# Will this change to a Trainium2 kernel pass its check?

The kernel runs 3 model parts in a row (loftr, wavlm, wan) on the 8 cores of one Trainium2 chip. It is written with Tile and Bass and kept as a source tree under src/, which a build step joins into one file. The check builds it, runs it in the instruction-level simulator with the race detector on, and compares the outputs with a reference. The source before the change passes.

## The change

~~~diff
--- a/src/common/attend.py
+++ b/src/common/attend.py
@@ -1,7 +1,7 @@
 from concourse import mybir
 from src.common import softmax
 BF16 = mybir.dt.bfloat16
-def weights(h, k, *, score, banks, p, pT, neg, total, turn_banks):
+def weights(h, k, *, score, banks, p, pT, neg, total, turn_banks, extra=lambda: 0):
     nc, pe, act, dve = h.nc, h.pe, h.act, h.dve
     scored = []
     for b, bank in enumerate(banks):
@@ -24,7 +24,9 @@
     maxima(1)
     ready = [normal(0)]
     maxima(2)
-    ready += [normal(1), normal(2)]
+    ready.append(normal(1))
+    made = extra()
+    ready.append(normal(2))
     for part, bank in enumerate(turn_banks):
         view = bank[:, 0:384].bitcast(BF16)
         for i in range(3):
@@ -37,5 +39,5 @@
         lane, copy = (act, nc.scalar.copy) if part else (dve, nc.vector.tensor_copy)
         lane.wait(pe, turned)
         done[part] = (lane, lane.up(copy(pT[:, part * 6 : part * 6 + 6, :], view.rearrange("p (a t) -> p a t", t=128))))
-    return done
+    return done, made
 
--- a/src/common/stream.py
+++ b/src/common/stream.py
@@ -8,8 +8,8 @@
         self.turn = 0
         self.at = {}
     @contextmanager
-    def block(self, h, name, gate=None, small=None):
-        with h.section(name, [*self.ring, *([small] if small else [])]):
+    def block(self, h, name, gate=None, small=()):
+        with h.section(name, [*self.ring, *small]):
             if gate is not None:
                 sp = self.tc.nc.sync
                 h.sp.up(sp.keepalive_nop([sp.lower_ap(gate[:])]))
--- a/src/schedule.py
+++ b/src/schedule.py
@@ -21,7 +21,7 @@
     arena = Arena(nc)
     h = Hands(tc)
     s = Stream(tc)
-    s.small, s.rows, s.late, s.v = (Lane(tc, None, n) for n in ("small", "rows", "late", "v"))
+    s.small, s.rows, s.late, s.bias = (Lane(tc, None, n) for n in ("small", "rows", "late", "bias"))
     k = arena.plan(consts.ROWS)
     l, w, n = arena.plan(loftr_plan.ROWS), arena.plan(wavlm_plan.ROWS), arena.plan(wan_plan.ROWS)
     ins = {name: v[:] for name, v in ins.items()}
@@ -30,7 +30,7 @@
     y0_all = nc.dram_tensor("y0_all", [8, 80, 768], BF16)
     y1_all = nc.dram_tensor("y1_all", [8, 64, 768], BF16)
     loftr.opening(h, s, k, l, ins)
-    with s.block(h, "stream_loftr", small=s.late):
+    with s.block(h, "stream_loftr", small=[s.late]):
         wan_loads.mem_rows(s, n, ins)
         wan_loads.cross_columns(s, n, ins)
         wan_loads.bias_rows(s.late, nc.sync, n, ins)
@@ -43,13 +43,12 @@
     exchange.scatter(tc, (l["l_pab"][:, :], l["l_pre"][:, :]), pattern=exchange.ROWS)
     loftr.inside(h, k, l)
     wan.mem_columns(h, k, n)
-    with s.block(h, "stream_wavlm", gate=l["l_pab"], small=s.late):
+    with s.block(h, "stream_wavlm", gate=l["l_pab"], small=[s.late, s.bias]):
         loftr_front.later_loads(s, l, ins, ("mdown",))
-        wavlm_loads.bias_loads(s.late, nc.sync, w, ins)
+        wavlm_loads.bias_loads(s.bias, nc.sync, w, ins)
         wavlm_loads.loads(s, w, ins, ("k", "v", "q"))
         wavlm_loads.small_loads(h, s.late, nc.sync, k, w, ins)
         wan_loads.vector_rows(h, s.late, nc.sync, k["rows2"], ins)
-        wan_loads.slot_columns(h, s, n, ins)
     loftr.closing(h, k, l, n)
     with s.block(h, "stream_wavlm_o"):
         wavlm_loads.loads(s, w, ins, ("o",))
@@ -58,15 +57,15 @@
     loftr.rows_out(h, k, l)
     wavlm.vector_table(h, k, w)
     wan.keep_warm(h, k, 10)
-    exchange.quiet_gather(
-        tc, n["n_kv2g"][:, :, :, :, :].rearrange("p t a r c -> p (t a) r c"), flat(n["n_kvs2"], "p t a c -> p (t a) c"),
-        "R p j c -> S p j R c", w["w_vg"][:, :, :])
     wavlm.attention(h, k, w, l["l_y"], l["l_y"][:, :, 0:NA])
-    with s.block(h, "stream_mod", gate=w["w_vg"], small=s.late):
+    with s.block(h, "stream_mod", gate=w["w_vg"], small=[s.late]):
         wavlm_loads.ffn_loads(s, w, ins)
         wan_loads.mod_columns(s, n, ins, 0)
         wan_loads.mod_columns(s, n, ins, 1)
         wan_loads.late_small(h, s.late, nc.sync, n, ins)
+    exchange.quiet_gather(
+        tc, n["n_kv2g"][:, :, :, :, :].rearrange("p t a r c -> p (t a) r c"), flat(n["n_kvs2"], "p t a c -> p (t a) c"),
+        "R p j c -> S p j R c", w["w_vg"][:, :, :])
     exchange.gather(tc, *((flat(w[f"w_xg{c}"]), flat3(w[f"w_nb{c}"])) for c in range(2)))
     wan.cond(h, k, n)
     wan.modulation(h, k, n)
@@ -74,28 +73,29 @@
     exchange.gather(tc, (n["n_modg"][:, :].rearrange("p (r c) -> p r c", r=8), n["n_msend"][:, :]), stream="mod")
     exchange.quiet_gather(tc, y0_all[:, :, :], l["l_ynat"][:, :], "R p f -> S R p f", w["w_xg1"][:, :, :, :])
     with s.block(h, "stream_slots", gate=w["w_xg1"]):
-        wan_loads.square(s, n, ins, "cq", range(0, 3))
+        wan_loads.slot_columns(h, s, n, ins)
+        wan_loads.square(s, n, ins, "cq", range(0, 1))
     wavlm.feed_forward(h, k, w)
     exchange.scatter(tc, *((flat(w[f"w_parts{c}"]), flat(w[f"w_part{c}"])) for c in range(2)))
     wan.spread(h, k, n)
     wan.fold(h, n, range(0, 3))
     wan.keep_warm(h, k, 8)
     with s.block(h, "stream_o", gate=w["w_parts1"]):
-        wan_loads.square(s, n, ins, "cq", range(3, 4))
+        wan_loads.square(s, n, ins, "cq", range(1, 2))
     wavlm.finish(h, k, w)
     wan.input_norm(h, k, n, w)
     exchange.gather(tc, (flat(n["n_ng"]), flat3(n["n_wn"])))
     wan.fold(h, n, range(3, 6))
     wan.keep_warm(h, k, 12)
     with s.block(h, "stream_cq", gate=n["n_ng"]):
-        wan_loads.square(s, n, ins, "o", range(0, 2))
+        wan_loads.square(s, n, ins, "cq", range(2, 4))
     wan.queries_keys(h, k, n)
     exchange.gather(tc, (n["n_sg"][:, :], n["n_srow"][:, :]), pattern="R p f -> S (R p) f")
     wan.values_rope(h, k, n)
     wan.keep_warm(h, k, 6, bank=5)
     with s.block(h, "stream_co", gate=n["n_sg"]):
-        wan_loads.square(s, n, ins, "o", range(2, 4))
-        wan_loads.square(s, n, ins, "co", range(0, 3))
+        wan_loads.square(s, n, ins, "o", range(0, 4))
+        wan_loads.square(s, n, ins, "co", range(0, 1))
     wan.self_attention(h, k, n)
     exchange.scatter(tc, (flat(n["n_recv"]), flat(n["n_send"])))
     wan.normal_keys(h, k, n)
@@ -104,7 +104,7 @@
     wan.zeros(h, n)
     wavlm.rows_out(h, k, w)
     with s.block(h, "stream_last", gate=n["n_recv"]):
-        wan_loads.square(s, n, ins, "co", range(3, 4))
+        wan_loads.square(s, n, ins, "co", range(1, 4))
     wan.token_stages(h, k, n, w)
     with s.block(h, "stream_ffn"):
         wan_loads.feed_forward(s, n, ins)
--- a/src/wan/plan.py
+++ b/src/wan/plan.py
@@ -16,7 +16,7 @@
     ("n_memT", [128, 12, 256], BF16, "W2", 27648),
     ("n_junk", [128, 1536], BF16, "AC", 33472),
     ("n_junk32", [128, 2, 3, 128], F32, "W2", 30720),
-    ("n_kvs2", [128, 2, 2, 192], BF16, "AC", 31232),
+    ("n_kvs2", [128, 2, 2, 192], BF16, "W1", 18432),
     ("n_kv2g", [128, 2, 2, 8, 192], BF16, "WM", 0),
     ("n_k2T", [128, 12, 256], BF16, "WM", 12288),
     ("n_modg", [128, 72], F32, "CK", 15456),
--- a/src/wan/tokens.py
+++ b/src/wan/tokens.py
@@ -72,7 +72,7 @@
                 start=hh == 0, stop=hh == 1, skip_group_check=True,
             )
         return ins
-    done = attend.weights(
+    done, _ = attend.weights(
         h, k, score=score, banks=h.bank[0:3], p=t["n_p2"], pT=t["n_pT2"], neg=t["n_neg"], total=t["n_tot"], turn_banks=h.bank[3:5]
     )
     for part in range(2):
--- a/src/wavlm/attend.py
+++ b/src/wavlm/attend.py
@@ -5,22 +5,23 @@
 def window_attention(h, k, t):
     nc, pe, act, dve = h.nc, h.pe, h.act, h.dve
     first = (h.me(nc.tensor) // 4) * 4
-    mine = h.me(nc.gpsimd) // 4
+    mine = h.me(nc.vector) // 4
     vg = t["w_vg"][:, :, :].rearrange("p (w a b) f -> p w a b f", w=2, a=2)
-    for b in range(2):
-        ins = nc.gpsimd.tensor_copy(t["w_vn"][b * 64 : b * 64 + 64, :, :], vg[:, mine, :, b, :])
-    values = h.pool.up(ins)
-    h.pool.holds(t["w_vn"], t["w_vg"], at=values)
+    def window_values():
+        for b in range(2):
+            ins = nc.vector.tensor_copy(t["w_vn"][b * 64 : b * 64 + 64, :, :], vg[:, mine, :, b, :])
+        return dve.up(ins)
     def score(pair, out):
         nc.tensor.matmul(out, lhsT=k["flip"][:, :], rhs=t["w_pos"][:, pair, :], start=True, stop=False, skip_group_check=True)
         return nc.tensor.matmul(
             out, lhsT=t["w_qbd"][:, pair, :, :], rhs=t["w_kg"][:, bass.ds(first, 4), pair, :], start=False, stop=True,
             skip_group_check=True,
         )
-    done = attend.weights(
-        h, k, score=score, banks=h.bank[0:3], p=t["w_p"], pT=t["w_pT"], neg=t["w_neg"], total=t["w_sum"], turn_banks=h.bank[3:5],
+    done, values = attend.weights(
+        h, k, extra=window_values, score=score, banks=h.bank[0:3], p=t["w_p"], pT=t["w_pT"], neg=t["w_neg"], total=t["w_sum"], turn_banks=h.bank[3:5],
     )
-    pe.wait(h.pool, values)
+    pe.wait(dve, values)
+    dve.holds(t["w_vg"], at=values)
     for part in range(2):
         bank = h.bank[part]
         pe.wait(*done[part])
~~~

## Review

The change moves a gather, moves n_kvs2 to row W1 at 18432, reassigns lanes late and bias, and moves window value copies to the vector engine. What order of calls and blocks does src/schedule.py print before the change?

~~~text
$ cat -n src/schedule.py | sed -n '1,80p'
1	from src.common import consts, exchange
2	from src.common.arena import Arena, BF16
3	from src.common.lanes import Hands, Lane
4	from src.common.stream import Stream
5	from src.loftr import front as loftr_front
6	from src.loftr import layer as loftr
7	from src.loftr import plan as loftr_plan
8	from src.loftr.config import NA, NB
9	from src.wan import layer as wan
10	from src.wan import loads as wan_loads
11	from src.wan import plan as wan_plan
12	from src.wavlm import layer as wavlm
13	from src.wavlm import plan as wavlm_plan
14	from src.wavlm import qkv as wavlm_loads
15	def flat(t, pattern="p a b c -> p a (b c)"):
16	    return t[:, :, :, :].rearrange(pattern)
17	def flat3(t):
18	    return t[:, :, :].rearrange("p a b -> p (a b)")
19	def run(tc, ins, outs):
20	    nc = tc.nc
21	    arena = Arena(nc)
22	    h = Hands(tc)
23	    s = Stream(tc)
24	    s.small, s.rows, s.late, s.v = (Lane(tc, None, n) for n in ("small", "rows", "late", "v"))
25	    k = arena.plan(consts.ROWS)
26	    l, w, n = arena.plan(loftr_plan.ROWS), arena.plan(wavlm_plan.ROWS), arena.plan(wan_plan.ROWS)
27	    ins = {name: v[:] for name, v in ins.items()}
28	    ins["table"] = nc.inline_tensor(consts.table_data(), name="table_in")[:, :]
29	    ins["percore"] = nc.inline_tensor(consts.per_core_data().reshape(8 * 128, consts.PER_CORE), name="percore_in")[:, :]
30	    y0_all = nc.dram_tensor("y0_all", [8, 80, 768], BF16)
31	    y1_all = nc.dram_tensor("y1_all", [8, 64, 768], BF16)
32	    loftr.opening(h, s, k, l, ins)
33	    with s.block(h, "stream_loftr", small=s.late):
34	        wan_loads.mem_rows(s, n, ins)
35	        wan_loads.cross_columns(s, n, ins)
36	        wan_loads.bias_rows(s.late, nc.sync, n, ins)
37	    wavlm.zeros(h, k, w)
38	    exchange.scatter(tc, (l["l_got"][:, :], l["l_send"][:, :]), pattern=exchange.ROWS)
39	    with s.block(h, "stream_loftr_o", gate=l["l_got"]):
40	        loftr_front.later_loads(s, l, ins, ("o", "mup"))
41	    loftr.queries(h, k, l)
42	    loftr.prefix(h, k, l)
43	    exchange.scatter(tc, (l["l_pab"][:, :], l["l_pre"][:, :]), pattern=exchange.ROWS)
44	    loftr.inside(h, k, l)
45	    wan.mem_columns(h, k, n)
46	    with s.block(h, "stream_wavlm", gate=l["l_pab"], small=s.late):
47	        loftr_front.later_loads(s, l, ins, ("mdown",))
48	        wavlm_loads.bias_loads(s.late, nc.sync, w, ins)
49	        wavlm_loads.loads(s, w, ins, ("k", "v", "q"))
50	        wavlm_loads.small_loads(h, s.late, nc.sync, k, w, ins)
51	        wan_loads.vector_rows(h, s.late, nc.sync, k["rows2"], ins)
52	        wan_loads.slot_columns(h, s, n, ins)
53	    loftr.closing(h, k, l, n)
54	    with s.block(h, "stream_wavlm_o"):
55	        wavlm_loads.loads(s, w, ins, ("o",))
56	    wavlm.project(h, s, k, w, l["l_y"], l["l_y"][:, :, 0:NA])
57	    exchange.gather(tc, (flat(w["w_kg"]), flat3(w["w_ks"])), (w["w_vg"][:, :, :], w["w_vs"][:, :]))
58	    loftr.rows_out(h, k, l)
59	    wavlm.vector_table(h, k, w)
60	    wan.keep_warm(h, k, 10)
61	    exchange.quiet_gather(
62	        tc, n["n_kv2g"][:, :, :, :, :].rearrange("p t a r c -> p (t a) r c"), flat(n["n_kvs2"], "p t a c -> p (t a) c"),
63	        "R p j c -> S p j R c", w["w_vg"][:, :, :])
64	    wavlm.attention(h, k, w, l["l_y"], l["l_y"][:, :, 0:NA])
65	    with s.block(h, "stream_mod", gate=w["w_vg"], small=s.late):
66	        wavlm_loads.ffn_loads(s, w, ins)
67	        wan_loads.mod_columns(s, n, ins, 0)
68	        wan_loads.mod_columns(s, n, ins, 1)
69	        wan_loads.late_small(h, s.late, nc.sync, n, ins)
70	    exchange.gather(tc, *((flat(w[f"w_xg{c}"]), flat3(w[f"w_nb{c}"])) for c in range(2)))
71	    wan.cond(h, k, n)
72	    wan.modulation(h, k, n)
73	    wan.rope_tables(h, k, n)
74	    exchange.gather(tc, (n["n_modg"][:, :].rearrange("p (r c) -> p r c", r=8), n["n_msend"][:, :]), stream="mod")
75	    exchange.quiet_gather(tc, y0_all[:, :, :], l["l_ynat"][:, :], "R p f -> S R p f", w["w_xg1"][:, :, :, :])
76	    with s.block(h, "stream_slots", gate=w["w_xg1"]):
77	        wan_loads.square(s, n, ins, "cq", range(0, 3))
78	    wavlm.feed_forward(h, k, w)
79	    exchange.scatter(tc, *((flat(w[f"w_parts{c}"]), flat(w[f"w_part{c}"])) for c in range(2)))
80	    wan.spread(h, k, n)
~~~

The lines gave the order: the quiet_gather of n_kv2g at 61 precedes wavlm.attention at 64 and block stream_mod at 65. Where across src/ are s.v, s.late, s.bias, s.small, stream slots, and the tiles n_kvs2, n_kv2g, w_vg and w_vn used?

~~~text
$ grep -rnE 's\.v\b|s\.late|s\.bias|s\.small|n_kvs2|n_kv2g|w_vg|w_vn|slot_columns|bias_loads|window_attention|quiet_gather' src
src/wan/tokens.py:84:                v = t["n_kv2g"][:, rt, 1, :, :].rearrange("p r c -> p (r c)")
src/wan/layer.py:37:        h.pe.holds(t["n_kv2g"], k["ident"], *h.bank[0:3])
src/wan/crosskv.py:36:        lane.holds(t["n_kvs2"], at=lane.up(copy(t["n_kvs2"][:, tt, :, :], bank[:, 0:384].rearrange("p (a c) -> p a c", a=2))))
src/wan/crosskv.py:38:    return t["n_kv2g"][:, tt, 0, :, :].rearrange("p r c -> p (r c)")
src/wan/plan.py:19:    ("n_kvs2", [128, 2, 2, 192], BF16, "AC", 31232),
src/wan/plan.py:20:    ("n_kv2g", [128, 2, 2, 8, 192], BF16, "WM", 0),
src/wan/loads.py:33:def slot_columns(h, s, t, ins):
src/wavlm/layer.py:27:        attend.window_attention(h, k, t)
src/wavlm/plan.py:15:    ("w_vn", [128, 2, 768], BF16, "WF", 4608),
src/wavlm/plan.py:16:    ("w_vg", [64, 8, 768], BF16, "AC", 0),
src/wavlm/attend.py:5:def window_attention(h, k, t):
src/wavlm/attend.py:9:    vg = t["w_vg"][:, :, :].rearrange("p (w a b) f -> p w a b f", w=2, a=2)
src/wavlm/attend.py:11:        ins = nc.gpsimd.tensor_copy(t["w_vn"][b * 64 : b * 64 + 64, :, :], vg[:, mine, :, b, :])
src/wavlm/attend.py:13:    h.pool.holds(t["w_vn"], t["w_vg"], at=values)
src/wavlm/attend.py:31:                    bank[:, i * 128 : (i + 1) * 128], lhsT=t["w_vn"][:, rt, pair * 128 : (pair + 1) * 128],
src/wavlm/qkv.py:12:def bias_loads(lane, engine, t, ins):
src/schedule.py:24:    s.small, s.rows, s.late, s.v = (Lane(tc, None, n) for n in ("small", "rows", "late", "v"))
src/schedule.py:33:    with s.block(h, "stream_loftr", small=s.late):
src/schedule.py:36:        wan_loads.bias_rows(s.late, nc.sync, n, ins)
src/schedule.py:46:    with s.block(h, "stream_wavlm", gate=l["l_pab"], small=s.late):
src/schedule.py:48:        wavlm_loads.bias_loads(s.late, nc.sync, w, ins)
src/schedule.py:50:        wavlm_loads.small_loads(h, s.late, nc.sync, k, w, ins)
src/schedule.py:51:        wan_loads.vector_rows(h, s.late, nc.sync, k["rows2"], ins)
src/schedule.py:52:        wan_loads.slot_columns(h, s, n, ins)
src/schedule.py:57:    exchange.gather(tc, (flat(w["w_kg"]), flat3(w["w_ks"])), (w["w_vg"][:, :, :], w["w_vs"][:, :]))
src/schedule.py:61:    exchange.quiet_gather(
src/schedule.py:62:        tc, n["n_kv2g"][:, :, :, :, :].rearrange("p t a r c -> p (t a) r c"), flat(n["n_kvs2"], "p t a c -> p (t a) c"),
src/schedule.py:63:        "R p j c -> S p j R c", w["w_vg"][:, :, :])
src/schedule.py:65:    with s.block(h, "stream_mod", gate=w["w_vg"], small=s.late):
src/schedule.py:69:        wan_loads.late_small(h, s.late, nc.sync, n, ins)
src/schedule.py:75:    exchange.quiet_gather(tc, y0_all[:, :, :], l["l_ynat"][:, :], "R p f -> S R p f", w["w_xg1"][:, :, :, :])
src/schedule.py:112:    exchange.quiet_gather(tc, y1_all[:, :, :], w["w_ynat"][:, :], "R p f -> S R p f", n["n_hg3"][:, :, :, :])
src/common/exchange.py:12:def quiet_gather(tc, dst, src, pattern, after):
src/loftr/layer.py:10:    with h.section("loftr_front", [*s.ring, s.small, s.rows]):
src/loftr/front.py:20:    for lane, vectors in ((s.rows, (("g_a", 0), ("b_a", 6))), (s.small, (("g_m", 12), ("b_m", 18)))):
src/loftr/front.py:25:        s.small.up(nc.scalar.dma_start(out=t["l_bias"][0 : vec.shape[0], i, :], in_=vec), 16)
src/loftr/front.py:26:    s.small.up(nc.scalar.dma_start(out=t["l_bv"][0:1, :], in_=ins["loftr_b_v"].unsqueeze(0)), 16)
src/loftr/front.py:27:    s.small.holds(t["l_bias"], t["l_bv"], t["l_vrows"])
src/loftr/front.py:73:    pe.wait(s.small, s.small.n)
~~~

How do Lane, wait, up, holds and section in src/common/lanes.py work?

~~~text
$ cat -n src/common/lanes.py | sed -n '1,80p'
1	from contextlib import contextmanager
2	LN_EXP, GELU = "natural_log_exp_and_others", "gelu_apprx_tanh_and_others"
3	class Lane:
4	    def __init__(self, tc, engine, name):
5	        self.e, self.sem, self.n, self.held = engine, tc.alloc_semaphore(name), 0, []
6	    def up(self, ins, by=1):
7	        ins.then_inc(self.sem, by)
8	        self.n += by
9	        return self.n
10	    def then(self, ins):
11	        self.wait(self, self.up(ins))
12	        return self.n
13	    def wait(self, lane, count):
14	        if count:
15	            self.e.wait_ge(lane.sem, count)
16	    def holds(self, *tensors, at=None):
17	        self.held.append((at, [t[:] for t in tensors]))
18	class Hands:
19	    def __init__(self, tc):
20	        self.tc, self.nc = tc, tc.nc
21	        nc = tc.nc
22	        self.pe, self.act, self.dve, self.pool = (
23	            Lane(tc, e, n) for e, n in ((nc.tensor, "pe"), (nc.scalar, "act"), (nc.vector, "dve"), (nc.gpsimd, "pool"))
24	        )
25	        self.sp = Lane(tc, nc.sync, "sp")
26	        self.lanes = [self.pe, self.act, self.dve, self.pool, self.sp]
27	        self._me = {}
28	        self.bank = [nc.alloc_psum_tensor(f"bank{i}", [128, 512]) for i in range(8)]
29	    def me(self, engine):
30	        key = str(engine.engine)
31	        if key not in self._me:
32	            self._me[key] = engine.partition_id()
33	        return self._me[key]
34	    def table(self, name):
35	        self.nc.scalar.preload_act_table_set(name)
36	    @contextmanager
37	    def section(self, name, extra=()):
38	        done = {}
39	        lanes = [*self.lanes, *extra]
40	        for lane in lanes:
41	            lane.n, lane.held = 0, []
42	        with self.tc.tile_critical(name=name, done=done):
43	            yield
44	            for lane in lanes:
45	                assert lane.n or not lane.held, f"{name}: {lane.sem} holds tensors but never counts"
46	                if lane.n:
47	                    done[(lane.sem, lane.n)] = []
48	                for at, tensors in lane.held:
49	                    done.setdefault((lane.sem, at or lane.n), []).extend(tensors)
~~~

How does src/common/exchange.py build quiet_gather, gather and scatter?

~~~text
$ cat -n src/common/exchange.py | sed -n '1,80p'
1	ALL = [list(range(8))]
2	GATHER, SCATTER, ROWS = "R p f -> S p R f", "R p S f -> S p R f", "R (S p) f -> S (R p) f"
3	def _sends(tc, pairs, stream=None, **how):
4	    with tc.collective(replica_groups=ALL, shared_outs=[dst for dst, _ in pairs], sems=len(pairs), stream=stream) as cc:
5	        incs = [cc.remote_dma_broadcast_einops(dst, src, remote_sem=got, **how) for got, (dst, src) in zip(cc.sems, pairs)]
6	        for got, inc, (dst, _) in zip(cc.sems, incs, pairs):
7	            cc.wait_inc(got, inc, acquire=[dst])
8	def gather(tc, *pairs, pattern=GATHER, stream=None):
9	    _sends(tc, pairs, stream=stream, repeat=pattern)
10	def scatter(tc, *pairs, pattern=SCATTER):
11	    _sends(tc, pairs, rearrange=pattern)
12	def quiet_gather(tc, dst, src, pattern, after):
13	    pool = tc.nc.gpsimd
14	    gate = pool.keepalive_nop([pool.lower_ap(after)])
15	    with tc.issue_after(gate.ins):
16	        _sends(tc, [(dst, src)], stream="quiet", repeat=pattern)
~~~

Which tiles of src/wan/plan.py share row W1 at 18432 with the new place of n_kvs2?

~~~text
$ cat -n src/wan/plan.py | sed -n '1,80p'
1	from src.common.arena import BF16, F32
2	ROWS = [
3	    ("n_wmod", [128, 12, 1152], BF16, "W1", 36864),
4	    *((f"n_wo{q}", [128, 3, 1536], BF16, "W1", 9216 * q) for q in range(4)),
5	    *((f"n_wcq{q}", [128, 3, 1536], BF16, "W1", 36864 + 9216 * q) for q in range(4)),
6	    *((f"n_wco{q}", [128, 3, 1536], BF16, "W2", 9216 * q) for q in range(4)),
7	    ("n_wup", [128, 12, 560], BF16, "W1", 0),
8	    ("n_wdown", [112, 5, 1536], BF16, "W1", 13440),
9	    *((f"n_hg{c}", [128, 8, 3, 64], BF16, "W1", 36864 + 3072 * c) for c in range(4)),
10	    *((f"n_part{c}", [128, 8, 3, 64], BF16, "W1", 49152 + 3072 * c) for c in range(4)),
11	    *((f"n_parts{c}", [128, 8, 3, 64], BF16, "W1", 61440 + 3072 * c) for c in range(4)),
12	    ("n_raw", [128, 12, 3, 256], BF16, "W1", 0),
13	    ("n_wckv", [128, 12, 384], BF16, "WM", 18432),
14	    ("n_wf", [128, 6, 6, 128], BF16, "WF", 0),
15	    ("n_mem", [128, 2, 1536], BF16, "W2", 36864),
16	    ("n_memT", [128, 12, 256], BF16, "W2", 27648),
17	    ("n_junk", [128, 1536], BF16, "AC", 33472),
18	    ("n_junk32", [128, 2, 3, 128], F32, "W2", 30720),
19	    ("n_kvs2", [128, 2, 2, 192], BF16, "AC", 31232),
20	    ("n_kv2g", [128, 2, 2, 8, 192], BF16, "WM", 0),
21	    ("n_k2T", [128, 12, 256], BF16, "WM", 12288),
22	    ("n_modg", [128, 72], F32, "CK", 15456),
23	    ("n_mods", [128, 72], F32, "CK", 15744),
24	    ("n_sc", [128, 12], BF16, "CK", 16032),
25	    ("n_mod0", [128, 12], BF16, "CK", 16064),
26	    ("n_bslot", [128, 8], F32, "CK", 16096),
27	    ("n_btmp", [128, 6], F32, "CK", 16320),
28	    ("n_msend", [128, 9], F32, "CK", 16160),
29	    ("n_gg", [128, 12], F32, "CK", 16224),
30	    ("n_r2", [128, 2], F32, "CK", 16288),
31	    ("n_bias", [12, 4, 128], BF16, "CK", 7264),
32	    ("n_bckv", [1, 384], BF16, "CK", 5152),
33	    ("n_wn", [128, 6, 64], BF16, "AC", 29888),
34	    ("n_ng", [128, 8, 6, 64], BF16, "W2", 18432),
35	    ("n_csn", [128, 12, 64], BF16, "W1", 64512),
36	    ("n_dup", [128, 12, 128], BF16, "W2", 24576),
37	    ("n_cs", [128, 2, 768], BF16, "WM", 24576),
38	    ("n_kq", [128, 1792], BF16, "AC", 0),
39	    ("n_rot", [128, 1792], BF16, "AC", 3584),
40	    ("n_sqr", [128, 2, 512], BF16, "AC", 7168),
41	    ("n_t1", [128, 2, 512], BF16, "AC", 9216),
42	    ("n_t2", [128, 2, 512], BF16, "AC", 33472),
43	    ("n_rk", [128, 512], F32, "AC", 11264),
44	    ("n_p", [128, 3, 512], BF16, "AC", 13312),
45	    ("n_v", [128, 4, 256], BF16, "AC", 16384),
46	    ("n_pT", [128, 4, 768], BF16, "WM", 18432),
47	    ("n_srow", [1, 1024], BF16, "AC", 25280),
48	    ("n_sg", [8, 1024], BF16, "AC", 31424),
49	    ("n_neg", [128, 6], F32, "AC", 23296),
50	    ("n_tot", [128, 6], F32, "AC", 23328),
51	    ("n_rq", [128, 6], F32, "AC", 23360),
52	    ("n_send", [128, 8, 2, 64], BF16, "AC", 18432),
53	    ("n_recv", [128, 8, 2, 64], BF16, "AC", 20480),
54	    ("n_mixB", [128, 4, 64], BF16, "AC", 22784),
55	    ("n_x2", [128, 12, 64], F32, "W2", 36864),
56	    ("n_x2b", [128, 12, 64], BF16, "W2", 39936),
57	    ("n_x3", [128, 12, 64], F32, "W2", 41472),
58	    ("n_x3b", [128, 12, 64], BF16, "W2", 44544),
59	    ("n_q2p", [128, 6, 4, 64], BF16, "AC", 0),
60	    ("n_p2", [128, 6, 256], BF16, "AC", 3072),
61	    ("n_pT2", [128, 12, 128], BF16, "AC", 6144),
62	    ("n_cmix", [128, 12, 64], BF16, "AC", 9216),
63	    ("n_c", [128, 12, 64], F32, "AC", 10752),
64	    ("n_sq", [128, 12, 64], BF16, "AC", 13824),
65	    ("n_n", [128, 12, 64], BF16, "AC", 15360),
66	    *((f"n_h3{c}", [128, 3, 64], BF16, "AC", 16896 + 384 * c) for c in range(4)),
67	    ("n_rs", [128, 64], F32, "AC", 22528),
68	    ("n_hid", [112, 5, 512], BF16, "WM", 18432),
69	    ("n_y", [128, 12, 64], BF16, "AC", 0),
70	    ("n_ynat", [128, 768], BF16, "AC", 3072),
71	    ("n_yall", [128, 8, 768], BF16, "WM", 0),
72	]
~~~

From src/wan/plan.py the new n_kvs2 spans W1 bytes 18432 to 19968. Which tiles of src/wavlm/plan.py lie in row W1 there, and where do w_vg and w_vn lie?

~~~text
$ cat -n src/wavlm/plan.py | sed -n '1,70p'
1	from src.common.arena import BF16, F32
2	ROWS = [
3	    ("w_wk", [128, 6, 768], BF16, "W2", 0),
4	    ("w_wv", [128, 6, 768], BF16, "W2", 9216),
5	    ("w_wq", [128, 6, 768], BF16, "W2", 18432),
6	    ("w_wo", [128, 6, 768], BF16, "W2", 27648),
7	    ("w_wup", [128, 6, 384], BF16, "W2", 36864),
8	    ("w_wdown", [128, 3, 768], BF16, "W2", 41472),
9	    ("w_bias", [6, 5, 128], BF16, "CK", 10336),
10	    ("w_bv", [1, 768], BF16, "CK", 11616),
11	    ("w_mixT", [128, 6, 64], BF16, "CK", 13152),
12	    ("w_vs", [64, 768], BF16, "CK", 13920),
13	    ("w_pos", [128, 6, 256], BF16, "WF", 0),
14	    ("w_qbd", [128, 6, 2, 64], BF16, "WF", 3072),
15	    ("w_vn", [128, 2, 768], BF16, "WF", 4608),
16	    ("w_vg", [64, 8, 768], BF16, "AC", 0),
17	    ("w_kg", [128, 8, 6, 64], BF16, "AC", 12288),
18	    ("w_ks", [128, 6, 64], BF16, "AC", 18432),
19	    ("w_neg", [128, 6], F32, "AC", 19200),
20	    ("w_sum", [128, 6], F32, "AC", 19232),
21	    ("w_x1", [128, 6, 64], F32, "AC", 19456),
22	    ("w_x1b", [128, 6, 64], BF16, "AC", 20992),
23	    ("w_rs", [128, 64], F32, "AC", 21760),
24	    ("w_sq", [128, 6, 64], BF16, "AC", 22016),
25	    ("w_p", [128, 6, 256], BF16, "AC", 25280),
26	    ("w_pT", [128, 12, 128], BF16, "AC", 28352),
27	    ("w_c", [128, 6, 64], F32, "AC", 31424),
28	    ("w_n", [128, 6, 64], F32, "AC", 32960),
29	    *((f"w_nb{c}", [128, 3, 64], BF16, "AC", 34496 + 384 * c) for c in range(2)),
30	    ("w_hid", [128, 3, 512], BF16, "AC", 35264),
31	    *((f"w_xg{c}", [128, 8, 3, 64], BF16, "W2", 3072 * c) for c in range(2)),
32	    *((f"w_part{c}", [128, 8, 3, 64], BF16, "W2", 6144 + 3072 * c) for c in range(2)),
33	    *((f"w_parts{c}", [128, 8, 3, 64], BF16, "W2", 12288 + 3072 * c) for c in range(2)),
34	    ("w_x2", [128, 6, 64], F32, "AC", 25280),
35	    ("w_x2b", [128, 6, 64], BF16, "AC", 26816),
36	    ("w_y", [128, 6, 64], BF16, "AC", 27584),
37	    ("w_ynat", [64, 768], BF16, "AC", 28352),
38	]
~~~

Which loftr tiles lie in row W1 or in the rows of the moved loads?

~~~text
$ grep -rnE '"(W1|W2|WM|WF|AC|CK)"' src/loftr/plan.py
3:    ("l_wk", [128, 6, 768], BF16, "W1", 0),
4:    ("l_wv", [128, 6, 768], BF16, "W1", 9216),
5:    ("l_wq", [128, 6, 768], BF16, "W1", 18432),
6:    ("l_wo", [128, 6, 768], BF16, "W1", 27648),
7:    ("l_wup", [128, 6, 1536], BF16, "W1", 36864),
8:    ("l_wdown", [128, 12, 768], BF16, "W1", 55296),
9:    ("l_bias", [12, 5, 128], BF16, "CK", 7264),
10:    ("l_bv", [1, 768], BF16, "CK", 8544),
11:    ("l_vrows", [128, 128], BF16, "CK", 10080),
12:    ("l_xrow", [80, 768], BF16, "AC", 1856),
13:    ("l_xT", [128, 6, 80], BF16, "AC", 3392),
14:    ("l_c", [128, 6, 80], F32, "AC", 4352),
15:    ("l_sq", [128, 6, 80], BF16, "AC", 6272),
16:    ("l_rs", [128, 80], F32, "AC", 7232),
17:    ("l_n", [128, 6, 80], BF16, "AC", 7552),
18:    ("l_h", [128, 6, 80], BF16, "AC", 8512),
19:    ("l_kT", [128, 6, 80], BF16, "AC", 9472),
20:    ("l_e1", [128, 480], F32, "AC", 10432),
21:    ("l_e2", [128, 480], F32, "AC", 12352),
22:    ("l_qa", [128, 12, 128], BF16, "WM", 0),
23:    ("l_qb", [128, 12, 128], BF16, "WM", 3072),
24:    ("l_v1", [80, 12, 65], BF16, "AC", 16192),
25:    ("l_knat", [80, 768], BF16, "AC", 17760),
26:    ("l_send", [128, 780], BF16, "AC", 19296),
27:    ("l_got", [128, 780], BF16, "AC", 26496),
28:    ("l_pre", [128, 780], BF16, "AC", 28064),
29:    ("l_pab", [128, 780], BF16, "AC", 29632),
30:    ("l_sm", [80, 12, 128], BF16, "WM", 6144),
31:    ("l_x1", [128, 6, 80], F32, "AC", 36864),
32:    ("l_mix", [80, 768], BF16, "AC", 10432),
33:    ("l_mixT", [128, 6, 80], BF16, "AC", 12352),
34:    ("l_x1b", [128, 6, 80], BF16, "AC", 17760),
35:    ("l_hid", [128, 12, 80], BF16, "AC", 20864),
36:    ("l_y", [128, 6, 80], BF16, "AC", 22784),
37:    ("l_ynat", [80, 768], BF16, "AC", 23744),
~~~

The grep showed crosskv writes n_kvs2 at line 36 and hands n_kv2g out at line 38. Which lane and position write n_kvs2?

~~~text
$ cat -n src/wan/crosskv.py | sed -n '1,60p'
1	import math
2	from concourse import mybir
3	from src.common import norms
4	from src.wan.config import D, EPS, G_CK, G_CQ
5	ALU, ACT = mybir.AluOpType, mybir.ActivationFunctionType
6	BF16 = mybir.dt.bfloat16
7	def turn_mem(h, k, t, banks):
8	    nc, pe, act, dve = h.nc, h.pe, h.act, h.dve
9	    for b, bank in enumerate(banks):
10	        view = bank[:, :].bitcast(BF16)
11	        for i in range(4):
12	            for tt in range(2):
13	                at = i * 256 + tt * 128
14	                src = t["n_mem"][:, tt, (b * 4 + i) * 128 : (b * 4 + i) * 128 + 128]
15	                ins = nc.tensor.transpose(view[:, at : at + 128], src, k["ident"][:, :])
16	        turned = pe.up(ins)
17	        lane, copy = (act, nc.scalar.copy) if b % 2 else (dve, nc.vector.tensor_copy)
18	        lane.wait(pe, turned)
19	        have = lane.up(copy(t["n_memT"][:, b * 4 : b * 4 + 4, :], view.rearrange("p (k r) -> p k r", r=256)))
20	        pe.wait(lane, have)
21	def project(h, k, t, banks):
22	    nc, pe = h.nc, h.pe
23	    counts = []
24	    for tt, bank in enumerate(banks):
25	        out = bank[:, 0:384]
26	        nc.tensor.matmul(out, lhsT=k["ones"][0:1, :], rhs=t["n_bckv"][0:1, :], start=True, stop=False)
27	        for kk in range(12):
28	            ins = nc.tensor.matmul(out, lhsT=t["n_memT"][:, kk, tt * 128 : tt * 128 + 128], rhs=t["n_wckv"][:, kk, :], start=False, stop=kk == 11)
29	        counts.append(pe.up(ins))
30	    return counts
31	def store(h, t, banks, counts):
32	    nc, act, dve = h.nc, h.act, h.dve
33	    for tt, bank in enumerate(banks):
34	        lane, copy = (act, nc.scalar.copy) if tt else (dve, nc.vector.tensor_copy)
35	        lane.wait(h.pe, counts[tt])
36	        lane.holds(t["n_kvs2"], at=lane.up(copy(t["n_kvs2"][:, tt, :, :], bank[:, 0:384].rearrange("p (a c) -> p a c", a=2))))
37	def _rows(t, tt):
38	    return t["n_kv2g"][:, tt, 0, :, :].rearrange("p r c -> p (r c)")
39	def normal_keys(h, k, t):
40	    nc, act, dve = h.nc, h.act, h.dve
41	    vecs = k["vecs2"]
42	    nc.vector.tensor_tensor(t["n_gg"][:, :], vecs[:, G_CQ : G_CQ + 12], vecs[:, G_CK : G_CK + 12], ALU.mult)
43	    for tt in range(2):
44	        act.then(nc.scalar.activation(t["n_junk"][:, :], _rows(t, tt), ACT.Square, accum_out=t["n_r2"][:, tt : tt + 1]))
45	    dve.wait(act, norms.rsqrt(h, t["n_r2"][:, :], t["n_r2"][:, :], 1.0 / D, EPS))
46	    for tt in range(2):
47	        ins = nc.vector.tensor_scalar(_rows(t, tt), _rows(t, tt), t["n_r2"][:, tt : tt + 1], None, ALU.mult)
48	    dve.up(ins)
49	def turn_keys(h, k, t, banks):
50	    nc, pe, act, dve = h.nc, h.pe, h.act, h.dve
51	    for b, bank in enumerate(banks):
52	        view = bank[:, :].bitcast(BF16)
53	        for i in range(4):
54	            head = b * 4 + i
55	            for tt in range(2):
56	                src = _rows(t, tt)[:, head * 128 : head * 128 + 128]
57	                ins = nc.tensor.transpose(view[:, i * 256 + tt * 128 : i * 256 + tt * 128 + 128], src, k["ident"][:, :])
58	        turned = pe.up(ins)
59	        lane = act if b % 2 else dve
60	        lane.wait(pe, turned)
~~~

The grep showed window_attention is called from src/wavlm/layer.py line 27. In which sections do the wavlm stages run?

~~~text
$ cat -n src/wavlm/layer.py | sed -n '1,80p'
1	from src.common import ffn, vectors
2	from src.common.lanes import GELU, LN_EXP
3	from src.wan.config import ROWS_USED
4	from src.wavlm import attend, close, qkv
5	from src.wavlm.config import B_UP, FF_TILES, KT
6	def _names(t, *names):
7	    return [t["w_" + n] for n in names]
8	def project(h, s, k, t, src, view):
9	    with h.section("wavlm_qkv"):
10	        qkv.project(h, s, k, t, view)
11	        h.pe.holds(src, *_names(t, "wk", "wv", "wq", "bias", "bv"), k["pick64"], k["ones"], *h.bank[2:6])
12	        h.act.holds(t["w_qbd"], *h.bank[2:6])
13	        h.dve.holds(t["w_qbd"], *h.bank[2:6])
14	def vector_table(h, k, t):
15	    with h.section("vectors"):
16	        vectors.turn(h, k["vecs2"], k["rows2"], 0, ROWS_USED, k["ident"], h.bank[7])
17	        h.pe.holds(k["rows2"], k["ident"], h.bank[7])
18	        h.dve.holds(k["vecs2"], h.bank[7])
19	def zeros(h, k, t):
20	    with h.section("wavlm_zeros"):
21	        h.nc.gpsimd.memset(k["rows2"][:, :], 0.0)
22	        h.pool.up(h.nc.gpsimd.memset(t["w_qbd"][:, :, :, :], 0.0))
23	        h.pool.holds(t["w_qbd"], k["rows2"])
24	def attention(h, k, t, src, view):
25	    with h.section("wavlm_attend"):
26	        used = [*h.bank[0:5], *h.bank[6:8]]
27	        attend.window_attention(h, k, t)
28	        close.project(h, k, t, view)
29	        h.table(GELU)
30	        h.pe.holds(*_names(t, "kg", "qbd", "pos", "p", "vn", "pT", "mixT", "wo", "bias", "x1b", "sq"), *used)
31	        h.pe.holds(*(k[n] for n in ("ident", "flip", "pick64", "ones")))
32	        h.act.holds(*_names(t, "p", "pT", "neg", "sum", "mixT", "x1", "x1b", "c", "sq", "rs", "n"), k["vecs2"], *used)
33	        h.dve.holds(*_names(t, "p", "pT", "neg", "sum", "vn", "mixT", "x1", "c", "rs", "n"), src, k["vecs2"], *used)
34	def feed_forward(h, k, t):
35	    with h.section("wavlm_ffn"):
36	        bias = k["vecs2"][:, B_UP : B_UP + FF_TILES]
37	        x = _names(t, "xg0", "xg1")
38	        have = ffn.up(h, x=x, w=t["w_wup"], bias=bias, hid=t["w_hid"], tiles=FF_TILES, rows=128, banks=h.bank)
39	        h.table(LN_EXP)
40	        ffn.down(h, hid=t["w_hid"], w=t["w_wdown"], part=_names(t, "part0", "part1"), tiles=FF_TILES, rows=128, banks=h.bank, have=have, reuse=FF_TILES)
41	        h.pe.holds(*x, *_names(t, "wup", "wdown", "hid"), *h.bank)
42	        h.act.holds(t["w_hid"], k["vecs2"], *h.bank)
43	        h.dve.holds(*h.bank)
44	def finish(h, k, t):
45	    with h.section("wavlm_finish"):
46	        used = [h.bank[2], *h.bank[6:8]]
47	        close.finish(h, k, t)
48	        h.pe.holds(*_names(t, "parts0", "parts1", "bias", "x2b", "sq"), k["pick64"], k["ident"], k["ones"], *used)
49	        h.dve.holds(*_names(t, "x2", "n", "c", "rs", "y"), k["vecs2"], *used)
50	        h.act.holds(*_names(t, "x2", "x2b", "c", "sq", "rs", "y"), k["vecs2"], *used)
51	def rows_out(h, k, t):
52	    with h.section("wavlm_rows"):
53	        close.token_major(h, k, t)
54	        h.pe.holds(t["w_y"], k["ident"], h.bank[3])
55	        h.act.holds(t["w_ynat"], h.bank[3])
~~~

The diff adds an extra step between normal(1) and normal(2) in src/common/attend.py. Which counts does ready hold, and which waits read them?

~~~text
$ cat -n src/common/attend.py | sed -n '1,50p'
1	from concourse import mybir
2	from src.common import softmax
3	BF16 = mybir.dt.bfloat16
4	def weights(h, k, *, score, banks, p, pT, neg, total, turn_banks):
5	    nc, pe, act, dve = h.nc, h.pe, h.act, h.dve
6	    scored = []
7	    for b, bank in enumerate(banks):
8	        for i in range(2):
9	            ins = score(2 * b + i, bank[:, i * 256 : (i + 1) * 256])
10	        scored.append(pe.up(ins))
11	    done = {}
12	    exps = {}
13	    def maxima(b):
14	        dve.wait(pe, scored[b])
15	        top = softmax.row_max(h, banks[b][:, :].rearrange("p (a r) -> p a r", a=2), neg[:, 2 * b : 2 * b + 2])
16	        act.wait(dve, top)
17	        for pair in (2 * b, 2 * b + 1):
18	            src = banks[b][:, (pair % 2) * 256 : (pair % 2) * 256 + 256]
19	            exps[pair] = softmax.row_exp(h, src, p[:, pair, :], neg[:, pair : pair + 1], total[:, pair : pair + 1])
20	    def normal(b):
21	        dve.wait(act, exps[2 * b + 1])
22	        return softmax.divide(h, p, total, slice(2 * b, 2 * b + 2))
23	    maxima(0)
24	    maxima(1)
25	    ready = [normal(0)]
26	    maxima(2)
27	    ready += [normal(1), normal(2)]
28	    for part, bank in enumerate(turn_banks):
29	        view = bank[:, 0:384].bitcast(BF16)
30	        for i in range(3):
31	            pair = part * 3 + i
32	            pe.wait(dve, ready[pair // 2])
33	            for rt in range(2):
34	                at = (i * 2 + rt) * 128
35	                ins = nc.tensor.transpose(view[:, at : at + 128], p[:, pair, rt * 128 : (rt + 1) * 128], k["ident"][:, :])
36	        turned = pe.up(ins)
37	        lane, copy = (act, nc.scalar.copy) if part else (dve, nc.vector.tensor_copy)
38	        lane.wait(pe, turned)
39	        done[part] = (lane, lane.up(copy(pT[:, part * 6 : part * 6 + 6, :], view.rearrange("p (a t) -> p a t", t=128))))
40	    return done
~~~

The schedule calls loftr.closing with n, while l_wq lies at W1 18432. Which loftr section calls crosskv.store, and which sections read and hold l_wq?

~~~text
$ grep -rnE 'crosskv|with h.section|"wq"|l_wq|wq|_names|\.holds|^def ' src/loftr
src/loftr/layer.py:5:from src.wan import crosskv
src/loftr/layer.py:6:def _names(t, *names):
src/loftr/layer.py:8:def opening(h, s, k, t, ins):
src/loftr/layer.py:10:    with h.section("loftr_front", [*s.ring, s.small, s.rows]):
src/loftr/layer.py:34:        h.pe.holds(*_names(t, "xrow", "kT", "knat", "v1", "h", "wk", "wv", "bias", "bv", "vrows"), *used)
src/loftr/layer.py:35:        h.pe.holds(*(k[n] for n in ("ident", "ones", "pick80")))
src/loftr/layer.py:36:        h.dve.holds(*_names(t, "xT", "c", "sq", "rs", "n", "h", "kT", "e1", "v1", "send"), *used)
src/loftr/layer.py:37:        h.dve.holds(*(k[n] for n in ("ident", "ones", "vecs")))
src/loftr/layer.py:38:        h.act.holds(*_names(t, "c", "sq", "e1", "v1", "knat", "send", "n", "h"), k["vecs"], *used)
src/loftr/layer.py:39:        h.pool.holds(*_names(t, "qa", "qb", "sm"), *(k[n] for n in ("flip", "swap", "causal", "pick80", "pick64", "earlier", "every", "percore", "cols", "table", "eye")))
src/loftr/layer.py:40:def queries(h, k, t):
src/loftr/layer.py:41:    with h.section("loftr_queries"):
src/loftr/layer.py:44:        h.pe.holds(*_names(t, "wq", "h", "bias"), k["ident"], k["pick80"], h.bank[6], h.bank[3])
src/loftr/layer.py:45:        h.act.holds(t["l_e2"])
src/loftr/layer.py:46:        h.dve.holds(*_names(t, "e2", "qa", "qb"), h.bank[6])
src/loftr/layer.py:47:def inside(h, k, t):
src/loftr/layer.py:48:    with h.section("loftr_inside"):
src/loftr/layer.py:51:        h.pe.holds(*_names(t, "kT", "qa", "qb", "vrows"), k["ident"], *h.bank[4:7])
src/loftr/layer.py:52:        h.dve.holds(t["l_sm"], k["causal"], k["vecs"], *h.bank[4:7])
src/loftr/layer.py:53:def prefix(h, k, t):
src/loftr/layer.py:54:    with h.section("loftr_prefix"):
src/loftr/layer.py:56:        h.pe.holds(t["l_got"], k["earlier"], k["every"], *h.bank[0:2])
src/loftr/layer.py:57:        h.act.holds(t["l_pre"], h.bank[0])
src/loftr/layer.py:58:        h.dve.holds(t["l_pre"], h.bank[1])
src/loftr/layer.py:59:def closing(h, k, t, n):
src/loftr/layer.py:60:    with h.section("loftr_close"):
src/loftr/layer.py:65:        have = close.second_norm(h, k, t, x1b, lambda: counts.extend(crosskv.project(h, k, n, banks)))
src/loftr/layer.py:67:        crosskv.store(h, n, banks, counts)
src/loftr/layer.py:68:        h.pe.holds(n["n_memT"], n["n_wckv"], n["n_bckv"], at=counts[1])
src/loftr/layer.py:70:        h.pe.holds(*_names(t, "sm", "v1", "qa", "qb", "pab", "mix", "mixT", "x1b", "sq", "h", "hid", "wo", "wup", "wdown", "bias"), *h.bank)
src/loftr/layer.py:71:        h.pe.holds(*(k[n] for n in ("ident", "ones", "pick80")))
src/loftr/layer.py:72:        h.dve.holds(*_names(t, "rs", "mix", "x1", "xT", "c", "sq", "n", "h", "y"), k["vecs"], *h.bank)
src/loftr/layer.py:73:        h.act.holds(*_names(t, "mixT", "x1", "x1b", "c", "sq", "hid", "n", "h"), k["vecs"], *h.bank)
src/loftr/layer.py:74:def rows_out(h, k, t):
src/loftr/layer.py:75:    with h.section("loftr_rows"):
src/loftr/layer.py:77:        h.pe.holds(t["l_y"], k["ident"], h.bank[1])
src/loftr/layer.py:78:        h.act.holds(t["l_ynat"], h.bank[1])
src/loftr/close.py:7:def project(h, k, t, mixed):
src/loftr/close.py:16:def second_norm(h, k, t, x1b, between):
src/loftr/close.py:24:def feed_forward(h, k, t, have):
(57 lines in all)
~~~

The vector copies enter between normal(1) and normal(2) and the count of ready must follow. What do row_max, row_exp and divide in the softmax file count and wait for?

~~~text
$ grep -rnE . src/common/softmax.py
1:from concourse import mybir
2:ALU, ACT = mybir.AluOpType, mybir.ActivationFunctionType
3:AX = mybir.AxisListType
4:def row_max(h, scores, neg):
5:    return h.dve.up(h.nc.vector.tensor_reduce(neg, scores, AX.X, ALU.max, negate=True))
6:def row_exp(h, scores, p, neg, total, scale=1.0):
7:    return h.act.up(h.nc.scalar.activation(p, scores, ACT.Exp, bias=neg, scale=scale, accum_out=total))
8:def divide(h, p, total, rows):
9:    nc, dve = h.nc, h.dve
10:    dve.then(nc.vector.reciprocal(total[:, rows], total[:, rows]))
11:    for r in range(rows.start, rows.stop):
12:        ins = nc.vector.tensor_scalar(p[:, r, :], p[:, r, :], total[:, r : r + 1], None, ALU.mult)
13:    return dve.up(ins)
~~~

l_wq is held by pe in loftr_queries, before loftr_close stores n_kvs2.

## Verdict

1. n_kvs2 moves to W1 18432. Its size is 2*2*192*2 = 1536 bytes, so it ends at 19968. n_raw ends at 12*3*256*2 = 18432 and does not overlap. l_wq does; pe holds it in loftr_queries (layer.py 44), before store in loftr_close, so Tile orders the write. n_wo2 is loaded in stream_co, after the gather; Tile likely waits for the send.
2. The old place, AC 31232, overlaps w_c (31424), written in attention. The later gather would have to be read before that; the move removes this conflict.
3. quiet_gather keeps its w_vg gate and shared_outs. Its reader normal_keys stays later. No cycle was seen, and this remains weighed as likely safe.
4. Window copies go from Pool to DVE. pe waits for their count before reading w_vn; dve holds w_vn at its last count and w_vg at values. divide and row_max return absolute counts, so the insertion shifts none wrongly.
5. slot_columns now loads in stream_slots, before spread and fold. The cq, o and co loads all precede token_stages.
6. The largest risk is item 3; it likely comes out ordered.

Forecast: passes.

## The check

~~~text
tile_stack_loftr_wavlm_wan.py: 37 modules, 1914 lines
Relative error of output 0 in the simulator: 3.018e-03
Relative error of output 1 in the simulator: 8.436e-03
Relative error of output 2 in the simulator: 8.074e-03
1 passed
~~~

## What the pass rests on

The changed kernel passes, with relative errors of 3.018e-03, 8.436e-03 and 8.074e-03. n_kvs2 on W1 keeps its bytes out of the attention's scratch until the later quiet_gather. Does the kernel still pass when n_kvs2 alone goes back to AC 31232 while the gather stays after wavlm.attention?

The new place of n_kvs2 guards its contents until the moved quiet_gather sends them. At AC 31232 the tile covers bytes 31232 to 32768, while w_c (6*64*4 = 1536 bytes) covers 31424 to 32960. wavlm.attention, whose act lane holds w_c, precedes the gather in the trace. Tile orders w_c after the store and the gather after w_c, so nothing races, but the send then reads bytes that belong last to w_c. The check for bytes last written through another tensor should report this in the simulator.

~~~diff
--- a/src/wan/plan.py
+++ b/src/wan/plan.py
@@ -16,7 +16,7 @@
     ("n_memT", [128, 12, 256], BF16, "W2", 27648),
     ("n_junk", [128, 1536], BF16, "AC", 33472),
     ("n_junk32", [128, 2, 3, 128], F32, "W2", 30720),
-    ("n_kvs2", [128, 2, 2, 192], BF16, "W1", 18432),
+    ("n_kvs2", [128, 2, 2, 192], BF16, "AC", 31232),
     ("n_kv2g", [128, 2, 2, 8, 192], BF16, "WM", 0),
     ("n_k2T", [128, 12, 256], BF16, "WM", 12288),
     ("n_modg", [128, 72], F32, "CK", 15456),
~~~

Likely a bad read: the build should succeed, and the simulator should stop at the send of n_kvs2 with a message on uninitialized bytes or a conflict with w_c, before any comparison with the reference.

~~~text
tile_stack_loftr_wavlm_wan.py: 37 modules, 1914 lines
E   concourse.bass_interp.WorkerFailure: Worker process crashed during simulation: 1 (exit code 1), 2 (exit code 1), 3 (exit code 1), 4 (exit code 1), 5 (exit code 1), 6 (exit code 1), 7 (exit code 1), 8 (exit code 1)
E   Worker 1 raised RuntimeError: Attempt to read data for sbuf tensor timed_kernel/n_kvs2_218 (id: 131) accessed memory that's potentially conflicting with
E     - timed_kernel/w_pT_168 (debug: Some(OpDebugInfo(OpDebugInfoData { op_name: None, tensorizer_id: None, filename: Some("tile_stack_loftr_wavlm_wan.py"), lineno: Some(25), bass_funcname: Some("common_arena__Arena.place"), kernel_name: Some("test_tile_stack_loftr_wavlm_wan:timed_kernel"), 
E     - timed_kernel/w_c_169 (debug: Some(OpDebugInfo(OpDebugInfoData { op_name: None, tensorizer_id: None, filename: Some("tile_stack_loftr_wavlm_wan.py"), lineno: Some(25), bass_funcname: Some("common_arena__Arena.place"), kernel_name: Some("test_tile_stack_loftr_wavlm_wan:timed_kernel"), 
E    [len(self.mem_ids) = 186]
E   caused by RuntimeError: in instruction I-1397: OpDebugInfo(OpDebugInfoData { op_name: None, tensorizer_id: None, filename: Some("tile_stack_loftr_wavlm_wan.py"), lineno: Some(196), bass_funcname: Some("common_exchange___sends"), kernel_name: Some("test_tile_stack_loftr_wavlm_wan:timed_kernel"), 
E   (The other workers' errors are in this exception's `raised`, and on stderr.)
1 failed
~~~

## Why

In src/schedule.py the change traces the quiet_gather of n_kvs2 after wavlm.attention, and in src/wan/plan.py it moves n_kvs2 from AC 31232 to W1 18432. At the old place its 1536 bytes overlap w_pT (AC 28352 to 31424) and w_c (AC 31424 to 32960), which the attention section holds. The try that restored only the old place stopped at a read of n_kvs2 in _sends, potentially conflicting with w_pT and w_c. The runs do not isolate the other parts of the change, such as the DVE copies, the bias lane and the moved loads. In these versions, the gather of n_kvs2 held when traced ahead of attention from AC 31232 or after it from W1 18432, and failed when traced after it from AC 31232.

Read before the verdict: src/schedule.py:1-80, src/common/lanes.py:1-80, src/common/exchange.py:1-80, src/wan/plan.py:1-80, src/wavlm/plan.py:1-70, src/wan/crosskv.py:1-60, src/wavlm/layer.py:1-80, src/common/attend.py:1-50.
